# Will this change to a Trainium2 kernel pass its check?

The kernel runs 3 model parts in a row (pe, gru, lumina) on the 8 cores of one Trainium2 chip. It is written with Tile and Bass and kept as a source tree under src/, which a build step joins into one file. The check builds it, runs it in the instruction-level simulator with the race detector on, and compares the outputs with a reference. The source before the change passes.

## The change

~~~diff
--- a/src/common/banks.py
+++ b/src/common/banks.py
@@ -7,14 +7,14 @@
     ("v", (6,), "start", "qkv", ()),
     ("spare", (7,), "start", "qkv", ()),
     ("max", (0, 1, 2, 3), "qkv", "att", ("tile", "q", "k")),
-    ("mod", (5,), "att", "att", ()),
-    ("score", (4, 5), "att", "att", ("mod",)),
+    ("score", (4, 5), "att", "att", ()),
     ("out", (6, 7), "att", "att", ()),
     ("own", (2, 3), "wo", "wo", ()),
     ("wo", (0, 1, 2, 3), "wo", "wo", ("own",)),
     ("norm", (4, 5), "wo", "wo", ()),
+    ("mod", (7,), "wo", "up", ()),
     ("warm_wo", (6,), "wo", "wo", ()),
-    ("up", (0, 1, 2, 3, 6, 7, 4, 5), "up", "up", ()),
+    ("up", (0, 1, 2, 3, 6, 7, 4, 5), "up", "up", ("mod",)),
     ("down", (0, 1, 2, 3), "down", "down", ()),
     ("rows0", (4, 7), "gru_out", "gru_out", ()),
     ("gate_rx", (0, 1), "gru", "gru", ()),
--- a/src/common/norm.py
+++ b/src/common/norm.py
@@ -39,10 +39,14 @@
     m = root(k, banks[1], n, total, width, eps, ln, rstd)
     k.dve.after(k.act, m)
     k.dve.after(k.dve, centred[half])
-    m = k.dve.chain(nc.vector.tensor_mul(c, c, rstd.unsqueeze(1).broadcast_to([P, chunks, n])))
-    k.act.after(k.dve, m)
-    marks = [(line, affine(k, line, out[:, i], c[:, i], gain(i), bias(i))) for i, line in ((i, (k.dve, k.act)[i % 2]) for i in range(chunks))]
-    return marks[-2:]
+    scaled = [k.dve.mark(nc.vector.tensor_mul(c[:, a:b], c[:, a:b], rstd.unsqueeze(1).broadcast_to([P, half, n]))) for a, b in ((0, half), (half, chunks))]
+    marks = []
+    for line, rows, m in ((k.act, range(half), scaled[0]), (k.dve, range(half, chunks), scaled[1])):
+        line.after(k.dve, m)
+        for i in rows:
+            last = affine(k, line, out[:, i], c[:, i], gain(i), bias(i))
+        marks.append((line, last))
+    return marks
 def short_norm(k, x_mark, x, xb, c, sq, ln, rstd, chunks, n, width, eps, banks, out, gain, bias, idle, follow):
     nc, sb, half = k.nc, k.sb, chunks // 2
     wide = lambda column: column.unsqueeze(2).broadcast_to([P, column.shape[1], n])
--- a/src/lumina/load.py
+++ b/src/lumina/load.py
@@ -9,8 +9,9 @@
     w, sb = k.ins["lumina_w_o"], k.sb
     return [("l_w_o0", sb.l_w_o[:, 0], w[0:128, :]), ("l_w_o1", sb.l_w_o[0:64, 1], w[128:192, :])]
 def mod_weights(k):
-    src = rows(k, "lumina_w_mod")
-    return [(f"l_mod{i}", k.sb.l_w_mod[:, 4 * i : 4 * i + 4], src[:, 4 * i : 4 * i + 4]) for i in range(3)]
+    sb, src = k.sb, rows(k, "lumina_w_mod")
+    parts = ((sb.l_w_mod1, 768, 256), (sb.l_w_mod0, 0, 640), (sb.l_w_mod2, 640, 128), (sb.l_w_mod3, 1024, 128))
+    return [(f"l_mod{i}", dst[:, :, :], src[:, :, at : at + n]) for i, (dst, at, n) in enumerate(parts)]
 def mlp_weights(k):
     sb, out = k.sb, []
     for key, dst, name in (("l_gate", sb.l_w_gate, "lumina_w_gate"), ("l_up", sb.l_w_up, "lumina_w_up")):
--- a/src/lumina/mod.py
+++ b/src/lumina/mod.py
@@ -14,28 +14,28 @@
     k.pool.chain(nc.gpsimd.tensor_mul(sb.l_c0[:, :], sb.l_th[:, :], cond))
     k.pool.chain(nc.gpsimd.tensor_add(sb.l_c0[:, :], sb.l_c0[:, :], cond))
     return k.pool.mark(nc.gpsimd.tensor_scalar_mul(sb.l_silu[:, :], sb.l_c0[:, :], 0.5))
-class Columns:
-    def __init__(self, k, silu):
-        self.k, self.silu, self.next = k, silu, 0
-    def blocks(self, count):
-        k, sb = self.k, self.k.sb
-        k.pe.after(k.pool, self.silu)
-        for i in range(3):
-            k.stream.wait(k.pe, f"l_mod{i}")
-        for j in range(self.next, self.next + count):
-            for c in range(KC):
-                out, w = sb.bank(BANK)[:, j : j + 1], sb.l_w_mod[:, c, j * P : (j + 1) * P]
-                inst = k.nc.tensor.matmul(out, lhsT=w, rhs=sb.l_silu[:, c : c + 1], start=(c == 0), stop=(c == KC - 1))
-        self.next += count
-        self.mark = k.pe.mark(inst)
-    def add(self):
-        k, sb = self.k, self.k.sb
-        k.dve.after(k.pe, self.mark)
-        self.read = k.dve.mark(k.nc.vector.tensor_add(sb.l_modown[:, :], sb.bank(BANK)[:, 0:9], vectors.col(k, "lumina_b_mod", 0, 9)))
-def send(k, read, past):
-    for line, m in (*past, (k.dve, read)):
+def chunk(k, j, silu):
+    nc, sb = k.nc, k.sb
+    w, key, at = {5: (sb.l_w_mod2, "l_mod2", 0), 6: (sb.l_w_mod1, "l_mod0", 0), 7: (sb.l_w_mod1, "l_mod0", 1), 8: (sb.l_w_mod3, "l_mod3", 0)}.get(
+        j, (sb.l_w_mod0, "l_mod1", j)
+    )
+    k.pe.after(k.pool, silu)
+    k.stream.wait(k.pe, key)
+    for c in range(KC):
+        inst = nc.tensor.matmul(sb.bank(BANK)[:, j : j + 1], lhsT=w[:, c, at * P : (at + 1) * P], rhs=sb.l_silu[:, c : c + 1], start=(c == 0), stop=(c == KC - 1))
+    return inst
+def columns(k, silu, blocks):
+    for j in blocks:
+        inst = chunk(k, j, silu)
+    return k.pe.mark(inst)
+def send(k, mark, past):
+    for line, m in past:
         k.pool.after(line, m)
-    k.x.gather("mod", k.sb.l_mod[:, :, :], k.sb.l_modown[:, :])
+    nc, sb = k.nc, k.sb
+    k.dve.after(k.pe, mark)
+    k.pool.after(k.dve, read := k.dve.mark(nc.vector.tensor_add(sb.l_modown[:, :], sb.bank(BANK)[:, 0:9], vectors.col(k, "lumina_b_mod", 0, 9))))
+    k.x.gather("mod", sb.l_mod[:, :, :], sb.l_modown[:, :])
+    return read
 def gains(k):
     nc, sb = k.nc, k.sb
     k.x.arrived(k.dve, "mod")
--- a/src/lumina/plan.py
+++ b/src/lumina/plan.py
@@ -6,7 +6,10 @@
 ROWS = (
     ("l_w_qkv", W0, (P, 12, 576), BF, "down", "l_qkv"),
     ("l_w_o", W0 + 13824, (P, 2, 1536), BF, "down", "l_wo"),
-    ("l_w_mod", W_DN, (P, 12, 1152), BF, "start", "qkv"),
+    ("l_w_mod0", A0 + 29184, (P, 12, 640), BF, "wo", "wo"),
+    ("l_w_mod3", A0 + 44544, (P, 12, 128), BF, "wo", "wo"),
+    ("l_w_mod1", 4096, (P, 12, 256), BF, "att", "wo"),
+    ("l_w_mod2", A0 + 20736, (P, 12, 128), BF, "wo", "wo"),
     ("l_w_gate", W0 + 47616, (P, 12, 512), BF, "gru", "l_ff"),
     ("l_w_up", W0 + 59904, (P, 12, 512), BF, "gru", "l_ff"),
     ("l_w_down", W0 + 72192, (P, 4, 1536), BF, "gru", "l_down"),
--- a/src/pe/attention.py
+++ b/src/pe/attention.py
@@ -7,7 +7,6 @@
 SPARE = 9
 EARLY = 2
 LATER = (1, 3)
-COLUMNS = (2, 2, 2, 0, 3, 0)
 class State:
     def __init__(self, k):
         self.max_ring, self.score_ring = softmax.Pass(BANKS_MAX), softmax.Pass(BANKS_SCORE)
@@ -84,7 +83,7 @@
     k.pe.after(k.pool, p.blank)
     k.pe.after(k.act, n.copied[TILES - 1])
     return State(k)
-def run(k, p, s, columns):
+def run(k, p, s):
     for i in (1, 2):
         p.turns[i, 1].hold(k.pe)
     for which in range(2):
@@ -94,13 +93,9 @@
     maxes = s.maxes
     units = [unit for job in JOBS for unit in units_of(job)]
     later = {}
-    for call, count in zip(p.beside, COLUMNS):
+    for call in p.beside:
         maxes.pop(0)()
         call()
-        if count:
-            columns.blocks(count)
-    columns.add()
-    k.pe.after(k.dve, columns.read)
     beside = len(maxes)
     for i in range(len(units) + 2 + LATER[-1]):
         if i < len(units):
--- a/src/pe/layer.py
+++ b/src/pe/layer.py
@@ -26,30 +26,37 @@
     nc, sb = k.nc, k.sb
     loads = start(k)
     loads.x[TILES - 1].done(k.sp)
-    for key, out, in_ in (*lumina_load.mod_weights(k), *load.output_weights(k), *load.up_weights(k)):
+    for key, out, in_ in (*load.output_weights(k), *load.up_weights(k), *load.down_weights(k)[:4]):
         k.stream.push(key, out, in_)
     projected, s = first.run(k, loads)
     k.pe.after(k.act, projected.tables)
     k.cols = vectors.turn(k, loads.late, project.BANK_SPARE)
-    columns = mod.Columns(k, mod.condition(k, (k.pool, k.cols)))
-    attention.run(k, projected, s, columns)
-    down = load.down_weights(k)
-    for key, out, in_ in down[:4]:
-        k.stream.push(key, out, in_, [(k.pe, columns.mark)])
+    silu = mod.condition(k, (k.pool, k.cols))
+    attention.run(k, projected, s)
     k.sp.after(k.pe, projected.last)
     k.sp.after(k.pe, projected.turns[2, 0].turned)
     k.sp.after(k.dve, projected.turns[2, 0].raw)
     load.own_rows(k, loads.own)
-    for key, out, in_ in down[4:]:
+    for key, out, in_ in (*load.down_weights(k)[4:], *lumina_load.mod_weights(k)[:1]):
         k.stream.push(key, out, in_)
-    warm(k, attention.BANKS_SCORE[1], 12)
+    mod_loads = lumina_load.mod_weights(k)
+    k.x.departed(k.sp, k.x.sent)
+    for (key, out, in_), free in zip(mod_loads[1:3], ((k.pe, s.weighed[2, 1, 9]), (k.dve, s.divided[2, 1]))):
+        k.stream.push(key, out, in_, [free])
     x_mark = output.own_transposed(k, loads.own, (s.max_ring.read[s.max_ring.count - 1],) * 2)
-    for h in range(2):
-        k.pe.after(k.dve, s.divided[2, h])
-    h2 = output.run(k, x_mark, s, lambda i: warm(k, banks.of("warm_wo"), (5, 12)[i]))
+    k.stream.push(*mod_loads[3], [(k.dve, x_mark)])
+    warm(k, attention.BANKS_SCORE[1], 7)
+    def idle(i):
+        if i == 0:
+            k.pe.after(k.dve, s.divided[2, 1])
+            mod.columns(k, silu, (6, 7))
+            warm(k, banks.of("warm_wo"), 4)
+        else:
+            k.mod = mod.columns(k, silu, (0, 1, 2, 3, 4, 5, 8))
+            warm(k, banks.of("warm_wo"), 4)
+    h2 = output.run(k, x_mark, s, idle)
     tables.use(k, tables.GELU)
-    mod.send(k, columns.read, h2)
-    act, x2_mark = mlp.up(k, h2)
+    act, x2_mark = mlp.up(k, h2, (mod.BANK, mod.send(k, k.mod, h2)))
     tables.use(k, tables.GATES)
     for line in (k.act, k.dve):
         k.x.departed(line, k.x.sent)
--- a/src/pe/mlp.py
+++ b/src/pe/mlp.py
@@ -4,7 +4,7 @@
 from src.pe.plan import DN_HEAD
 HC = HIDDEN // P
 BANKS, BANKS_DOWN, BANKS_ROWS = banks.of("up"), banks.of("down"), banks.of("rows0")
-def up(k, ready):
+def up(k, ready, busy):
     nc, sb = k.nc, k.sb
     act = {}
     for line, mark in ready:
@@ -14,6 +14,7 @@
         if j % 4 == 0:
             k.stream.wait(k.pe, f"w_up{j // 4}")
         k.pe.after(k.act, act.get(j - 8))
+        k.pe.after(k.dve, busy[1] if BANKS[j % 8] == busy[0] else None)
         for c in range(KC):
             inst = nc.tensor.matmul(ps, lhsT=sb.w_up[:, j // 4, c, (j % 4) * P : (j % 4 + 1) * P], rhs=sb.pe_h2[:, c], start=(c == 0), stop=(c == KC - 1))
         k.act.after(k.pe, k.pe.mark(inst))
--- a/src/pe/plan.py
+++ b/src/pe/plan.py
@@ -6,7 +6,7 @@
     ("w_qkv", W_QKV, (P, 3, 8, P), BF, "start", "qkv"),
     ("w_o", W_O, (P, 8, 1024), BF, "start", "wo"),
     ("w_up", W_UP, (P, 8, 8, 512), BF, "start", "up"),
-    ("w_dn", W_DN, (P, DN_HEAD, 1024), BF, "att", "down"),
+    ("w_dn", W_DN, (P, DN_HEAD, 1024), BF, "start", "down"),
     ("w_dn_tail", W_DN + DN_HEAD * 2048, (P, 32 - DN_HEAD, 1024), BF, "att", "down"),
     ("pe_x", X_TILES, (P, 10, 1024), BF, "start", "qkv"),
     ("pe_hT", A0, (P, 8, 1280), BF, "start", "qkv"),
~~~

## Review

The diff moves w_dn to a "start" lifetime in src/pe/plan.py and places l_w_mod0 to l_w_mod3 at A0 offsets and at 4096 in src/lumina/plan.py. Starting from the src/pe/plan.py hunk: which tiles lie at A0, at 4096 and at W_DN, and between which phases is each one live?

~~~text
$ cat -n src/pe/plan.py | sed -n '1,60p'
1	from src.common.names import BF, F32, P
2	W_QKV, W_O, W_UP, W_DN, A0 = 4096, 10240, 26624, 92160, 157696
3	X_TILES = W_DN + 45056
4	DN_HEAD = 16
5	ROWS = (
6	    ("w_qkv", W_QKV, (P, 3, 8, P), BF, "start", "qkv"),
7	    ("w_o", W_O, (P, 8, 1024), BF, "start", "wo"),
8	    ("w_up", W_UP, (P, 8, 8, 512), BF, "start", "up"),
9	    ("w_dn", W_DN, (P, DN_HEAD, 1024), BF, "att", "down"),
10	    ("w_dn_tail", W_DN + DN_HEAD * 2048, (P, 32 - DN_HEAD, 1024), BF, "att", "down"),
11	    ("pe_x", X_TILES, (P, 10, 1024), BF, "start", "qkv"),
12	    ("pe_hT", A0, (P, 8, 1280), BF, "start", "qkv"),
13	    ("pe_hn", W_DN + 32768, (P, 4, 1024), BF, "start", "qkv"),
14	    ("pe_qb", A0 + 20736, (P, 2, 2, 512), BF, "start", "qkv"),
15	    ("pe_t1", A0 + 26624, (P, 2, 512), BF, "start", "qkv"),
16	    ("pe_t2", W_DN + 40960, (P, 2, 512), BF, "start", "qkv"),
17	    ("pe_cvb", A0 + 28672, (P, P), F32, "start", "qkv"),
18	    ("pe_qa", A0 + 29184, (P, 2, 1280), BF, "start", "att"),
19	    ("pe_ka", A0 + 34304, (P, 2, 1280), BF, "start", "att"),
20	    ("pe_va", A0 + 39424, (P, 10, 256), BF, "start", "att"),
21	    ("pe_cosT", A0 + 44544, (P, 1280), BF, "start", "qkv"),
22	    ("pe_sinT", A0 + 47104, (P, 1280), BF, "start", "qkv"),
23	    ("pe_mixall", A0 + 49664, (P, 8, 160), BF, "start", "wo"),
24	    ("v_bqkv", A0 + 53504, (1, 3, P), BF, "start", "qkv"),
25	    ("pe_angn", A0 + 52224, (P, 2, 10, 32), BF, "start", "qkv"),
26	    ("pe_angx", W_DN + 43008, (P, 8, 2, 32, 2), BF, "start", "qkv"),
27	    ("pe_PT0", A0, (P, 10, 512), BF, "att", "att"),
28	    ("pe_PT1", A0 + 10240, (P, 10, 512), BF, "att", "att"),
29	    ("pe_m2", A0 + 20480, (P, 2, 4, 2), F32, "att", "att"),
30	    ("pe_m1", A0 + 20608, (P, 2, 4), BF, "att", "att"),
31	    ("pe_ln", A0 + 20672, (P, 512), F32, "att", "att"),
32	    ("pe_rl", A0 + 22720, (P, 512), F32, "att", "att"),
33	    ("pe_mix", A0 + 24768, (P, 8, 160), BF, "att", "wo"),
34	    ("pe_xo", A0 + 44544, (P, 2, 1024), BF, "att", "att"),
35	    ("pe_xT", A0 + 52224, (P, 8, 160), BF, "att", "wo"),
36	    ("pe_x2", A0, (P, 8, 160), F32, "wo", "down"),
37	    ("pe_x2b", A0 + 5120, (P, 8, 160), BF, "wo", "wo"),
38	    ("pe_c", A0 + 7680, (P, 8, 160), F32, "wo", "wo"),
39	    ("pe_sq", A0 + 12800, (P, 8, 160), BF, "wo", "wo"),
40	    ("pe_h2", A0 + 15360, (P, 8, 160), BF, "wo", "up"),
41	    ("pe_rstd", A0 + 17920, (P, 2, 160), F32, "wo", "wo"),
42	    ("pe_hid", A0 + 29184, (P, 32, 160), BF, "up", "down"),
43	    ("pe_y0", A0 + 19200, (P, 8, 160), BF, "down", "l_att"),
44	    ("pe_y0n", A0 + 21760, (P, 2, 1024), BF, "down", "l_qkv"),
45	)
~~~

src/pe/plan.py puts w_qkv at 4096, pe_qa, pe_ka and pe_va from A0+29184 to A0+44544, pe_ln and pe_rl from A0+20672 to A0+24768, pe_xo at A0+44544. From the attention hunk, which removes the PE waits of the columns: what does PE still wait on before it writes the score and out banks, and which read is weighed[2, 1, 9] or divided[2, 1]?

~~~text
$ cat -n src/pe/attention.py | sed -n '1,80p'
1	from src.common import banks, softmax, tables
2	from src.common.names import AXIS, P
3	from src.pe.config import CHUNKS, SCALE, TILES
4	PIECES = ((0, 512), (512, 768))
5	BANKS_MAX, BANKS_SCORE, BANKS_OUT, BANKS_EARLY = banks.of("max")[::2], banks.of("score"), banks.of("out"), banks.of("tile")
6	JOBS = [(j, h) for j in range(len(CHUNKS)) for h in range(2)]
7	SPARE = 9
8	EARLY = 2
9	LATER = (1, 3)
10	COLUMNS = (2, 2, 2, 0, 3, 0)
11	class State:
12	    def __init__(self, k):
13	        self.max_ring, self.score_ring = softmax.Pass(BANKS_MAX), softmax.Pass(BANKS_SCORE)
14	        self.early_ring = softmax.Pass(BANKS_EARLY)
15	        self.rows, self.scored, self.weighed, self.inverse, self.divided = {}, {}, {}, {}, {}
16	        self.first, self.maxes, row = [], [], None
17	        for i, job in enumerate(JOBS):
18	            first, second, finish = max_units(k, self, job, self.early_ring if i < EARLY else self.max_ring)
19	            self.first += first if i < EARLY else []
20	            units = second if i < EARLY else first + second
21	            self.maxes += [units[0], *([row] if row else []), *units[1:]]
22	            row = finish
23	        self.maxes.append(row)
24	    def early(self, k, count):
25	        for _ in range(count):
26	            self.first.pop(0)()
27	def max_units(k, s, job, ring):
28	    sb, nc = k.sb, k.nc
29	    j, h = job
30	    _, _, t0, n, _, _ = CHUNKS[j]
31	    tiles = n // P
32	    m, marks = sb.pe_m1[:, h, 0:tiles], []
33	    def unit(t, i):
34	        k0, width = PIECES[i]
35	        softmax.max_unit(k, (ring, s.max_ring)[i], sb.pe_qa[:, h, t0 + t * P : t0 + (t + 1) * P], sb.pe_ka[:, h], k0, width, sb.pe_m2[:, h, t, i : i + 1])
36	        if (t, i) == (tiles - 1, 1):
37	            k.dve.after(*s.max_ring.read[s.max_ring.count - 1])
38	            marks.append(k.dve.mark(nc.vector.reduce_max(out=m, in_=sb.pe_m2[:, h, 0:tiles], axis=AXIS.X)))
39	    def finish():
40	        s.rows[job] = softmax.max_rows(k, m, marks[0], tiles, s.max_ring, sb.pe_qa[64:65, h, t0 : t0 + n], k.dve)
41	    return [lambda t=t: unit(t, 0) for t in range(tiles)], [lambda t=t: unit(t, 1) for t in range(tiles)], finish
42	def units_of(job):
43	    tiles = 512 // CHUNKS[job[0]][3]
44	    return [(job, t, tiles) for t in range(0, TILES, tiles)]
45	def score(k, s, job, t, tiles):
46	    sb, (j, h) = k.sb, job
47	    _, _, t0, n, _, _ = CHUNKS[j]
48	    probs = (sb.pe_PT0, sb.pe_PT1)[h]
49	    if t == 0:
50	        k.pe.after(k.dve, s.rows[job])
51	    free = (k.pe, s.weighed.get((j - 1, h, t + tiles - 1)))
52	    keys = [sb.pe_ka[:, h, u * P : (u + 1) * P] for u in range(t, t + tiles)]
53	    s.scored[job, t] = softmax.score_unit(k, s.score_ring, sb.pe_qa[:, h, t0 : t0 + n], keys, n, SCALE, probs[:, t : t + tiles, 0:n], free)
54	def value(k, s, job, t, tiles):
55	    sb, (j, h) = k.sb, job
56	    n = CHUNKS[j][3]
57	    probs = (sb.pe_PT0, sb.pe_PT1)[h]
58	    if t == 0:
59	        k.pe.after(k.dve, s.divided.get((j - 1, h)))
60	    for u in range(t, t + tiles):
61	        s.weighed[j, h, u] = softmax.value_unit(k, sb.bank(BANKS_OUT[h])[:, 0:n], sb.pe_va[:, u, h * P : h * P + P], probs[:, u, 0:n], s.scored[job, t], u == 0, u == TILES - 1)
62	def invert(k, s, job):
63	    sb, (j, h) = k.sb, job
64	    n = CHUNKS[j][3]
65	    mine, sums = softmax.halves(h == 1)
66	    k.act.after(k.pe, s.weighed[j, h, TILES - 1])
67	    k.act.after(k.dve, s.divided.get((j - 1, h)))
68	    k.act.chain(softmax.log(k, sb.pe_ln[mine, 0:n], sb.bank(BANKS_OUT[h])[sums, 0:n]))
69	    s.inverse[job] = k.act.mark(softmax.inverse(k, sb.pe_rl[mine, 0:n], sb.pe_ln[mine, 0:n]))
70	def divide(k, s, job):
71	    sb, (j, h) = k.sb, job
72	    _, _, _, n, each, own = CHUNKS[j]
73	    mine = softmax.halves(h == 1)[0]
74	    src = sb.bank(BANKS_OUT[h])[mine, 0:n].rearrange("p (c w) -> p c w", w=each)
75	    rec = sb.pe_rl[mine, 0:n].rearrange("p (c w) -> p c w", w=each)
76	    k.dve.after(k.act, s.inverse[job])
77	    s.divided[job] = k.dve.mark(k.nc.vector.tensor_mul(sb.pe_mix[mine, :, own : own + each], src, rec))
78	    if h == 1:
79	        k.pool.after(k.dve, s.divided[job])
80	        k.x.scatter(f"mix{j}", sb.pe_mixall[:, :, own : own + each], sb.pe_mix[:, :, own : own + each])
~~~

The lines show that score waits for s.rows on DVE, value waits on divided only for j above 0, weighed[2, 1, 9] is the last PE read of pe_va, and divided[2, 1] the DVE read of bank 7. Which PE waits stand between the entry to attention.run and the first score and value units, and in which order does divide run for h 0 and 1?

~~~text
$ cat -n src/pe/attention.py | sed -n '80,135p'
80	        k.x.scatter(f"mix{j}", sb.pe_mixall[:, :, own : own + each], sb.pe_mix[:, :, own : own + each])
81	def begin(k, p, n):
82	    for which in range(2):
83	        p.turns[0, which].hold(k.pe)
84	    k.pe.after(k.pool, p.blank)
85	    k.pe.after(k.act, n.copied[TILES - 1])
86	    return State(k)
87	def run(k, p, s, columns):
88	    for i in (1, 2):
89	        p.turns[i, 1].hold(k.pe)
90	    for which in range(2):
91	        k.pe.after(k.act, p.raw[2, which])
92	    k.pe.after(*s.early_ring.read[s.early_ring.count - 1])
93	    tables.use(k, tables.ATTENTION)
94	    maxes = s.maxes
95	    units = [unit for job in JOBS for unit in units_of(job)]
96	    later = {}
97	    for call, count in zip(p.beside, COLUMNS):
98	        maxes.pop(0)()
99	        call()
100	        if count:
101	            columns.blocks(count)
102	    columns.add()
103	    k.pe.after(k.dve, columns.read)
104	    beside = len(maxes)
105	    for i in range(len(units) + 2 + LATER[-1]):
106	        if i < len(units):
107	            score(k, s, *units[i])
108	        if i in p.late:
109	            p.late[i]()
110	        while maxes and len(maxes) > beside - (i + 1) * beside / (len(units) - SPARE):
111	            maxes.pop(0)()
112	        if 2 <= i < len(units) + 2:
113	            job, t, tiles = units[i - 2]
114	            k.pe.after(k.dve, p.values[2])
115	            value(k, s, job, t, tiles)
116	            if t + tiles == TILES:
117	                later[i + LATER[0]] = lambda job=job: invert(k, s, job)
118	                later[i + LATER[1]] = lambda job=job: divide(k, s, job)
119	        if i in later:
120	            later[i]()
121	    return s
~~~

The diff keeps vectors.turn(k, loads.late, project.BANK_SPARE), and banks.py gives the name spare to bank 7, which out also holds during attention. The PE wait on silu formerly stood inside attention.run. Which definitions and uses of turn, cols, BANK_SPARE, silu and condition does src hold?

~~~text
$ grep -rnE 'def turn|vectors\.turn|BANK_SPARE|k\.cols|def col\b|silu|def condition|of\("spare"\)|l_w_mod|l_th\b|l_c0' src
src/pe/first.py:15:        self.angles, self.fold, self.marks, self.tables = rope.Tables(k.sb.pe_angx, project.BANK_SPARE), project.Fold(), {}, {}
src/pe/first.py:27:    def turn(self, t):
src/pe/first.py:28:        norm.turn(self.k, self.n, t, banks.of("tile"), project.BANK_SPARE, IDLE.get(t, 0))
src/pe/first.py:77:    warm(k, project.BANK_SPARE, 3)
src/pe/first.py:137:        k.pe.after(k.pool, k.cols)
src/pe/first.py:138:        f.summed(2, 0, bank=project.BANK_SPARE)
src/pe/norm.py:30:def turn(k, s, t, banks, spare, idle):
src/pe/output.py:22:    k.dve.after(k.pool, k.cols)
src/pe/layer.py:33:    k.cols = vectors.turn(k, loads.late, project.BANK_SPARE)
src/pe/layer.py:34:    columns = mod.Columns(k, mod.condition(k, (k.pool, k.cols)))
src/pe/mlp.py:52:    def turn(self, chunks):
src/pe/project.py:4:BANK_Q, BANK_K, BANKS_TURN, BANK_V, BANK_SPARE = (banks.of(n) for n in ("q", "k", "pair", "v", "spare"))
src/gru/state.py:8:def turn_part(k, part, matrix, parity, first, last):
src/gru/state.py:33:def turn(k, g, s, zh, new, between):
src/common/tables.py:4:SILU = "silu_and_others"
src/common/rope.py:14:    def turn(self, k, jobs, spread):
src/common/vectors.py:28:def col(k, name, i=0, count=1):
src/common/vectors.py:49:def turn(k, batch, bank):
src/lumina/output.py:6:BANKS, BANKS_SUM, BANKS_NORM, BANK_SPARE = (banks.of(n) for n in ("part", "sum", "l_norm", "warm_wo2"))
src/lumina/output.py:27:    warm(k, BANK_SPARE, 3)
src/lumina/output.py:41:        consts.eps(k, EPS), BANKS_NORM, sb.l_h2[:, :, :], sb.l_g2[:, :], mod.vector(k, SHIFT_M, 0, KC), lambda i: warm(k, BANK_SPARE, (4, 8)[i]), gather,
src/lumina/mlp.py:8:    silu, hid = {}, {}
src/lumina/mlp.py:13:        k.pe.after(k.act, silu.get(j - 2))
src/lumina/mlp.py:19:        silu[j] = k.act.mark(nc.scalar.activation(out=sb.l_sg[:, j % 2], in_=gate, func=ACT.Silu))
src/lumina/mlp.py:24:        k.dve.after(k.act, silu[j])
src/lumina/project.py:48:def turn(k, i, mark):
src/lumina/plan.py:9:    ("l_w_mod", W_DN, (P, 12, 1152), BF, "start", "qkv"),
src/lumina/plan.py:13:    ("l_silu", 3264, (P, 12), BF, "start", "wo"),
src/lumina/plan.py:18:    ("l_th", 3776, (P, 12), F32, "start", "gru"),
src/lumina/plan.py:19:    ("l_c0", 3872, (P, 12), F32, "start", "gru"),
src/lumina/mod.py:8:def condition(k, cols):
src/lumina/mod.py:13:    k.pool.after(k.act, k.act.mark(nc.scalar.activation(out=sb.l_th[:, :], in_=cond, func=ACT.Tanh, scale=0.5)))
src/lumina/mod.py:14:    k.pool.chain(nc.gpsimd.tensor_mul(sb.l_c0[:, :], sb.l_th[:, :], cond))
src/lumina/mod.py:15:    k.pool.chain(nc.gpsimd.tensor_add(sb.l_c0[:, :], sb.l_c0[:, :], cond))
src/lumina/mod.py:16:    return k.pool.mark(nc.gpsimd.tensor_scalar_mul(sb.l_silu[:, :], sb.l_c0[:, :], 0.5))
src/lumina/mod.py:18:    def __init__(self, k, silu):
src/lumina/mod.py:19:        self.k, self.silu, self.next = k, silu, 0
src/lumina/mod.py:22:        k.pe.after(k.pool, self.silu)
src/lumina/mod.py:27:                out, w = sb.bank(BANK)[:, j : j + 1], sb.l_w_mod[:, c, j * P : (j + 1) * P]
src/lumina/mod.py:28:                inst = k.nc.tensor.matmul(out, lhsT=w, rhs=sb.l_silu[:, c : c + 1], start=(c == 0), stop=(c == KC - 1))
(43 lines in all)
~~~

Divide follows invert by later steps, h 0 before h 1 in JOBS, and src/pe/first.py line 137 makes PE wait for k.cols before a write to BANK_SPARE. Line 97 formerly zipped p.beside with six counts. From that hit: what do the closures in p.beside hold, how many are there, and which banks and waits do they use?

~~~text
$ cat -n src/pe/first.py | sed -n '66,145p'
66	    f.scale(2)
67	    f.turn(2)
68	    f.stats(4)
69	    f.scale(3)
70	    f.gain()
71	    f.turn(3)
72	    f.scale(4)
73	    f.stats(5)
74	    f.spread(0, 0, 1)
75	    f.stats(6)
76	    f.spread(0, 2, 3)
77	    warm(k, project.BANK_SPARE, 3)
78	    f.ready(0)
79	    f.product(0, 1)
80	    f.turn(4)
81	    f.product(0, 0)
82	    f.scale(5)
83	    f.turn(5)
84	    f.table(0)
85	    f.stats(7)
86	    f.spread(1, 0, 1)
87	    f.scale(6)
88	    f.turn(6)
89	    f.value_product(0, 0, 1)
90	    f.stats(8)
91	    f.spread(1, 2, 3)
92	    f.scale(7)
93	    f.turn(7)
94	    f.value_product(0, 2, 3)
95	    f.angled(0, 1)
96	    f.angled(0, 0)
97	    f.stats(9)
98	    f.scale(8)
99	    f.summed(0, 1)
100	    f.summed(0, 0, k.dve)
101	    f.table(1)
102	    f.spread(2, 0, 1, 2, 3)
103	    f.blank(8, 9)
104	    f.ready(1)
105	    f.product(1, 1)
106	    f.turn(8)
107	    f.scale(9)
108	    f.turn(9)
109	    f.angled(1, 1)
110	    f.product(1, 0)
111	    s = attention.begin(k, f.p, f.n)
112	    s.early(k, 2)
113	    f.summed(1, 1)
114	    f.table(2)
115	    f.ready(2)
116	    f.product(2, 1)
117	    f.angled(1, 0)
118	    s.early(k, 2)
119	    f.values(0)
120	    f.summed(1, 0)
121	    f.product(2, 0)
122	    f.angled(2, 1)
123	    s.early(k, 1)
124	    f.summed(2, 1)
125	    s.early(k, 1)
126	    f.value_product(1, 0, 1)
127	    s.early(k, 2)
128	    f.value_product(1, 2, 3)
129	    f.values(1)
130	    p = f.p
131	    k.norms, p.tables = f.n, f.tables[2]
132	    def value_product():
133	        f.value_product(2, 0, 1)
134	        p.last = f.marks[2]
135	    def queries():
136	        f.angled(2, 0)
137	        k.pe.after(k.pool, k.cols)
138	        f.summed(2, 0, bank=project.BANK_SPARE)
139	    none = lambda: None
140	    p.beside = (none, none, none, value_product, none, lambda: f.values(2))
141	    p.late = {0: queries}
142	    return p, s
~~~

p.beside holds exactly six entries, value_product fourth and f.values(2) sixth, and queries waits for k.cols at late step 0, before the first value unit at step 2; bank 7 keeps that guard. From the banks.py hunk: who held banks 4, 5, 6 and 7 before score and out, and who holds bank 7 beside mod in wo and up?

~~~text
$ cat -n src/common/banks.py | sed -n '1,60p'
1	from src.common.stages import STAGES
2	ROWS = (
3	    ("tile", (0, 1), "start", "qkv", ()),
4	    ("q", (2,), "start", "qkv", ()),
5	    ("k", (3,), "start", "qkv", ()),
6	    ("pair", (4, 5), "start", "qkv", ()),
7	    ("v", (6,), "start", "qkv", ()),
8	    ("spare", (7,), "start", "qkv", ()),
9	    ("max", (0, 1, 2, 3), "qkv", "att", ("tile", "q", "k")),
10	    ("mod", (5,), "att", "att", ()),
11	    ("score", (4, 5), "att", "att", ("mod",)),
12	    ("out", (6, 7), "att", "att", ()),
13	    ("own", (2, 3), "wo", "wo", ()),
14	    ("wo", (0, 1, 2, 3), "wo", "wo", ("own",)),
15	    ("norm", (4, 5), "wo", "wo", ()),
16	    ("warm_wo", (6,), "wo", "wo", ()),
17	    ("up", (0, 1, 2, 3, 6, 7, 4, 5), "up", "up", ()),
18	    ("down", (0, 1, 2, 3), "down", "down", ()),
19	    ("rows0", (4, 7), "gru_out", "gru_out", ()),
20	    ("gate_rx", (0, 1), "gru", "gru", ()),
21	    ("gate_z", (2, 3), "gru", "gru", ()),
22	    ("gate_h", (4,), "gru", "gru", ()),
23	    ("state", (5, 6), "down", "gru", ()),
24	    ("warm_gru", (7,), "gru", "gru", ()),
25	    ("shift", (7, 3), "gru", "gru", ("gate_z", "warm_gru")),
26	    ("angles", (1,), "gru", "gru", ("gate_rx",)),
27	    ("late", (1, 3), "gru", "gru_out", ("gate_rx", "gate_z", "shift", "angles")),
28	    ("norm_x", (0, 2), "gru_out", "l_in", ()),
29	    ("rows1_late", (5,), "gru_out", "l_in", ()),
30	    ("warm_in", (3,), "l_in", "l_in", ()),
31	    ("pack", (0, 1, 2), "l_qkv", "l_qkv", ()),
32	    ("mean", (3, 4, 5), "l_qkv", "l_qkv", ()),
33	    ("l_v", (6, 7), "l_qkv", "l_qkv", ()),
34	    ("l_score", (0, 1, 2), "l_att", "l_att", ()),
35	    ("l_max", (3, 4, 5), "l_att", "l_att", ()),
36	    ("l_out", (3, 4, 5), "l_att", "l_att", ("l_max",)),
37	    ("l_row", (6, 7), "l_att", "l_att", ()),
38	    ("warm_att", (7,), "l_att", "l_att", ("l_row",)),
39	    ("early", (7,), "l_att", "l_att", ("l_row", "warm_att")),
40	    ("part", (0, 1, 2, 6), "l_wo", "l_wo", ()),
41	    ("sum", (7, 0), "l_wo", "l_wo", ("part",)),
42	    ("rows1_early", (2,), "l_wo", "l_wo", ("part",)),
43	    ("l_norm", (3, 4), "l_wo", "l_wo", ()),
44	    ("warm_wo2", (5,), "l_wo", "l_wo", ()),
45	    ("gate", (0, 2), "l_ff", "l_ff", ()),
46	    ("gated", (1, 6), "l_ff", "l_ff", ()),
47	    ("part2", (3, 4, 5, 7), "l_down", "l_down", ()),
48	    ("sum2", (0, 6), "l_down", "l_down", ()),
49	    ("rows2", (1, 2), "l_down", "l_down", ()),
50	)
51	def checked(rows):
52	    stage, table = STAGES.index, {}
53	    for i, (name, banks, first, last, _) in enumerate(rows):
54	        for other, others, a, b, _ in rows[:i]:
55	            meet = stage(first) <= stage(b) and stage(a) <= stage(last) and set(banks) & set(others)
56	            assert not meet or other in rows[i][4], (other, name)
57	        table[name] = banks
58	    return table
59	TABLE = checked(ROWS)
60	def of(name):
~~~

Lines 3 to 17 of banks.py give 4 and 5 to pair, 7 to spare, out and, in stage up, up; before the change no row holds 7 in wo. From the plan hunks: which tiles are placed near W_DN, 4096 and A0+20736 to A0+47616, and with which stages?

~~~text
$ grep -rnE '^    \("[a-z_A-Z0-9]+", [A-Z0-9a-z_ +*]+, \(.*"(start|qkv|att|wo|up)"|^[A-Z0-9_, ]+ = .*(A0|W_DN|[0-9]{4})|def down_weights|STAGES =' src
src/pe/config.py:2:TOKENS, WIDTH, HIDDEN = 1280, 1024, 4096
src/pe/config.py:8:CHUNKS = ((0, 4, 0, 512, 64, 0), (4, 4, 512, 512, 64, 64), (8, 2, 1024, 256, 32, 128))
src/pe/plan.py:2:W_QKV, W_O, W_UP, W_DN, A0 = 4096, 10240, 26624, 92160, 157696
src/pe/plan.py:3:X_TILES = W_DN + 45056
src/pe/plan.py:6:    ("w_qkv", W_QKV, (P, 3, 8, P), BF, "start", "qkv"),
src/pe/plan.py:7:    ("w_o", W_O, (P, 8, 1024), BF, "start", "wo"),
src/pe/plan.py:8:    ("w_up", W_UP, (P, 8, 8, 512), BF, "start", "up"),
src/pe/plan.py:9:    ("w_dn", W_DN, (P, DN_HEAD, 1024), BF, "att", "down"),
src/pe/plan.py:10:    ("w_dn_tail", W_DN + DN_HEAD * 2048, (P, 32 - DN_HEAD, 1024), BF, "att", "down"),
src/pe/plan.py:11:    ("pe_x", X_TILES, (P, 10, 1024), BF, "start", "qkv"),
src/pe/plan.py:12:    ("pe_hT", A0, (P, 8, 1280), BF, "start", "qkv"),
src/pe/plan.py:13:    ("pe_hn", W_DN + 32768, (P, 4, 1024), BF, "start", "qkv"),
src/pe/plan.py:14:    ("pe_qb", A0 + 20736, (P, 2, 2, 512), BF, "start", "qkv"),
src/pe/plan.py:15:    ("pe_t1", A0 + 26624, (P, 2, 512), BF, "start", "qkv"),
src/pe/plan.py:16:    ("pe_t2", W_DN + 40960, (P, 2, 512), BF, "start", "qkv"),
src/pe/plan.py:17:    ("pe_cvb", A0 + 28672, (P, P), F32, "start", "qkv"),
src/pe/plan.py:18:    ("pe_qa", A0 + 29184, (P, 2, 1280), BF, "start", "att"),
src/pe/plan.py:19:    ("pe_ka", A0 + 34304, (P, 2, 1280), BF, "start", "att"),
src/pe/plan.py:20:    ("pe_va", A0 + 39424, (P, 10, 256), BF, "start", "att"),
src/pe/plan.py:21:    ("pe_cosT", A0 + 44544, (P, 1280), BF, "start", "qkv"),
src/pe/plan.py:22:    ("pe_sinT", A0 + 47104, (P, 1280), BF, "start", "qkv"),
src/pe/plan.py:23:    ("pe_mixall", A0 + 49664, (P, 8, 160), BF, "start", "wo"),
src/pe/plan.py:24:    ("v_bqkv", A0 + 53504, (1, 3, P), BF, "start", "qkv"),
src/pe/plan.py:25:    ("pe_angn", A0 + 52224, (P, 2, 10, 32), BF, "start", "qkv"),
src/pe/plan.py:26:    ("pe_angx", W_DN + 43008, (P, 8, 2, 32, 2), BF, "start", "qkv"),
src/pe/plan.py:27:    ("pe_PT0", A0, (P, 10, 512), BF, "att", "att"),
src/pe/plan.py:28:    ("pe_PT1", A0 + 10240, (P, 10, 512), BF, "att", "att"),
src/pe/plan.py:29:    ("pe_m2", A0 + 20480, (P, 2, 4, 2), F32, "att", "att"),
src/pe/plan.py:30:    ("pe_m1", A0 + 20608, (P, 2, 4), BF, "att", "att"),
src/pe/plan.py:31:    ("pe_ln", A0 + 20672, (P, 512), F32, "att", "att"),
src/pe/plan.py:32:    ("pe_rl", A0 + 22720, (P, 512), F32, "att", "att"),
src/pe/plan.py:33:    ("pe_mix", A0 + 24768, (P, 8, 160), BF, "att", "wo"),
src/pe/plan.py:34:    ("pe_xo", A0 + 44544, (P, 2, 1024), BF, "att", "att"),
src/pe/plan.py:35:    ("pe_xT", A0 + 52224, (P, 8, 160), BF, "att", "wo"),
src/pe/plan.py:36:    ("pe_x2", A0, (P, 8, 160), F32, "wo", "down"),
src/pe/plan.py:37:    ("pe_x2b", A0 + 5120, (P, 8, 160), BF, "wo", "wo"),
src/pe/plan.py:38:    ("pe_c", A0 + 7680, (P, 8, 160), F32, "wo", "wo"),
src/pe/plan.py:39:    ("pe_sq", A0 + 12800, (P, 8, 160), BF, "wo", "wo"),
src/pe/plan.py:40:    ("pe_h2", A0 + 15360, (P, 8, 160), BF, "wo", "up"),
src/pe/plan.py:41:    ("pe_rstd", A0 + 17920, (P, 2, 160), F32, "wo", "wo"),
(77 lines in all)
~~~

With the diff's offsets, the listing puts l_w_mod1 on w_qkv's bytes, l_w_mod0 on pe_qa, pe_ka and pe_va, l_w_mod2 on pe_ln and pe_rl, and l_w_mod3 on pe_xo; it did not show the placement check. From output.own_transposed and output.run in the layer hunk: which engine gives x_mark, and when is idle called?

~~~text
$ cat -n src/pe/output.py | sed -n '1,50p'
1	from src.common import banks, consts, norm, vectors
2	from src.common.names import ALU, P
3	from src.pe.config import EPS, KC, OWN, WIDTH
4	BANKS, BANKS_OWN, BANKS_NORM = banks.of("wo"), banks.of("own"), banks.of("norm")
5	def own_transposed(k, batch, free):
6	    nc, sb = k.nc, k.sb
7	    batch.done(k.pe)
8	    for half in range(2):
9	        ps = sb.bank_bf(BANKS_OWN[half])[:, 0 : 4 * OWN].rearrange("p (k t) -> p k t", k=4)
10	        k.pe.after(*free[half])
11	        for i in range(4):
12	            c = 4 * half + i
13	            nc.tensor.transpose(ps[:, i, 0:P], sb.pe_xo[:, 0, c * P : (c + 1) * P], sb.k_ident[:, :])
14	            inst = nc.tensor.transpose(ps[:, i, P:OWN], sb.pe_xo[0:32, 1, c * P : (c + 1) * P], sb.k_ident[0:32, 0:32])
15	        k.dve.after(k.pe, k.pe.mark(inst))
16	        mark = k.dve.mark(nc.vector.tensor_copy(sb.pe_xT[:, 4 * half : 4 * half + 4], ps))
17	    return mark
18	def run(k, x_mark, attention, idle):
19	    nc, sb = k.nc, k.sb
20	    bias = sb.v_bols[:, :].unsqueeze(2).broadcast_to([P, KC, OWN])
21	    k.dve.after(k.dve, x_mark)
22	    k.dve.after(k.pool, k.cols)
23	    for h in range(2):
24	        k.dve.after(k.pe, attention.weighed[2, h, 9])
25	    added = k.dve.mark(nc.vector.tensor_tensor(out=sb.pe_x2[:, :, :], in0=sb.pe_xT[:, :, :], in1=bias, op=ALU.add))
26	    for j in range(3):
27	        k.x.arrived(k.pe, f"mix{j}")
28	    for i in range(2):
29	        k.stream.wait(k.pe, f"w_o{i}")
30	    k.pe.after(k.dve, x_mark)
31	    read, parts = {}, []
32	    for m in range(KC):
33	        ps = sb.bank(BANKS[m % 4])[:, 0:OWN]
34	        k.pe.after(k.dve, read.get(m - 4))
35	        for r in range(KC):
36	            inst = nc.tensor.matmul(ps, lhsT=sb.w_o[:, r, m * P : (m + 1) * P], rhs=sb.pe_mixall[:, r], start=(r == 0), stop=(r == KC - 1))
37	        k.dve.after(k.pe, k.pe.mark(inst))
38	        k.dve.after(k.dve, added)
39	        read[m] = k.dve.mark(
40	            nc.vector.scalar_tensor_tensor(out=sb.pe_x2[:, m], in0=ps, scalar=vectors.col(k, "pe_ls_a", m), in1=sb.pe_x2[:, m], op0=ALU.mult, op1=ALU.add)
41	        )
42	        k.act.after(k.dve, read[m])
43	        parts.append((sb.pe_x2b[:, m], k.act, k.act.mark(nc.scalar.copy(sb.pe_x2b[:, m], sb.pe_x2[:, m]))))
44	    k.wo_done = k.pe.n
45	    return norm.feature_norm(
46	        k, sb.pe_x2[:, :, :], read[KC - 1], parts, sb.pe_c[:, :, :], sb.pe_sq[:, :, :], sb.pe_rstd[:, 1], sb.pe_rstd[:, 0], KC, OWN, WIDTH,
47	        consts.eps(k, EPS), BANKS_NORM, sb.pe_h2[:, :, :], lambda i: vectors.col(k, "pe_g_m", i), lambda i: vectors.col(k, "pe_b_m", i), idle,
48	    )
~~~

x_mark is a DVE mark taken after the PE reads of pe_xo, so l_w_mod3 waits for its bytes; output.run calls idle through norm.feature_norm. The diff reorders stream pushes and adds a k.x.departed on SP and l_mod waits before w_up. Where do push, wait, departed, gather and scatter live?

~~~text
$ grep -rnE 'class |def (push|wait|departed|arrived|gather|scatter|after|mark|chain|down_weights|up_weights|output_weights|own_rows|warm)\b|departed\(|stream\.(wait|push)|x\.sent' src/common
src/common/warm.py:1:def warm(k, bank, count):
src/common/arena.py:16:class Arena:
src/common/lines.py:1:class Line:
src/common/lines.py:7:    def mark(self, inst):
src/common/lines.py:11:    def chain(self, inst):
src/common/lines.py:15:    def after(self, line, value):
src/common/lines.py:19:class Batch:
src/common/stream.py:2:class Stream:
src/common/stream.py:8:    def push(self, key, out, in_, free=(), most=LANES):
src/common/stream.py:21:    def wait(self, line, key):
src/common/stream.py:25:    def arrived(self, line, i):
src/common/results.py:2:class Rows:
src/common/results.py:13:    def arrived(self, k, line):
src/common/rope.py:2:class Tables:
src/common/rope.py:29:class Turn:
src/common/exchange.py:1:class Exchange:
src/common/exchange.py:14:    def gather(self, key, dst, src, behind=None):
src/common/exchange.py:16:    def scatter(self, key, dst, src, behind=None):
src/common/exchange.py:18:    def arrived(self, line, key):
src/common/exchange.py:23:    def departed(self, line, sent):
src/common/softmax.py:2:class Pass:
~~~

The grep places push, wait and a lane limit in src/common/stream.py lines 2 to 25, and gather, scatter and departed in src/common/exchange.py. Since PE now waits for l_mod keys before the older w_up keys: how are lanes and counts assigned in push, what must be met before a lane is reused, and can wait meet another key's increment?

~~~text
$ cat -n src/common/stream.py | sed -n '1,40p'
1	LANES = 6
2	class Stream:
3	    def __init__(self, tc, sp):
4	        self.sp = sp
5	        self.sems = [tc.alloc_semaphore(f"stream_{i}") for i in range(LANES)]
6	        self.count = 0
7	        self.at = {}
8	    def push(self, key, out, in_, free=(), most=LANES):
9	        i, lane = self.count, self.count % LANES
10	        if i >= most:
11	            self.arrived(self.sp, i - most)
12	        for line, mark in free:
13	            self.sp.after(line, mark)
14	        self.sp.e.dma_start(out=out, in_=in_).then_inc(self.sems[lane], 16)
15	        self.at[key] = i
16	        self.count += 1
17	    def pieces(self, key, parts, free=(), most=LANES):
18	        for i, (out, in_) in enumerate(parts):
19	            self.push((key, i), out, in_, free, most)
20	        self.at[key] = self.count - 1, len(parts)
21	    def wait(self, line, key):
22	        last, count = self.at[key] if isinstance(self.at[key], tuple) else (self.at[key], 1)
23	        for i in range(max(last - count + 1, last - LANES + 1), last + 1):
24	            self.arrived(line, i)
25	    def arrived(self, line, i):
26	        lane, value = i % LANES, 16 * (i // LANES + 1)
27	        name = f"stream_{lane}"
28	        if line.seen.get(name, 0) < value:
29	            line.e.wait_ge(self.sems[lane], value)
30	            line.seen[name] = value
~~~

From the seventh on, a push with the default limit first waits on SP for the push six places earlier, so one lane's increments are serialised and a higher value covers the older keys; wait order on PE is harmless. The diff adds k.x.departed(k.sp, k.x.sent) after attention. In src/common/exchange.py: which semaphores and engine do scatter and gather use, and can the departed count be met by a later transfer?

~~~text
$ cat -n src/common/exchange.py | sed -n '1,60p'
1	class Exchange:
2	    def __init__(self, tc, nc):
3	        self.tc, self.nc = tc, nc
4	        self.left, self.sent = tc.alloc_semaphore("exchange_left"), 0
5	        self.came = {}
6	    def send(self, key, dst, src, behind=None, **pattern):
7	        if behind:
8	            self.arrived(*behind)
9	        sem = self.tc.alloc_semaphore(f"came_{key}")
10	        self.nc.gpsimd.remote_dma_broadcast_einops(dst, src, sem, self.left, **pattern)
11	        self.sent += self.nc.gpsimd.remote_dma_broadcast_local_sem_inc
12	        self.came[key] = (sem, 16)
13	        return self.sent
14	    def gather(self, key, dst, src, behind=None):
15	        return self.send(key, dst, src, behind, repeat="R p f -> S p R f")
16	    def scatter(self, key, dst, src, behind=None):
17	        return self.send(key, dst, src, behind, rearrange="R p S f -> S p R f")
18	    def arrived(self, line, key):
19	        sem, value = self.came[key]
20	        if line.seen.get(key, 0) < value:
21	            line.e.wait_ge(sem, value)
22	            line.seen[key] = value
23	    def departed(self, line, sent):
24	        if line.seen.get("left", 0) < sent:
25	            line.e.wait_ge(self.left, sent)
26	            line.seen["left"] = sent
~~~

The departed count on SP precedes the l_mod1 push, whose key PE must wait for before the sum that releases the mod gather, so no later increment can meet it. From the norm hunk: which marks order the centred halves, idle calls and two scaling writes, and which lines use affine's operands?

~~~text
$ cat -n src/common/norm.py | sed -n '1,72p'
1	from src.common.names import ACT, ALU, P
2	def affine(k, line, out, x, scale, shift):
3	    if line is k.act:
4	        return line.mark(k.nc.scalar.activation(out=out, in_=x, func=ACT.Identity, scale=scale, bias=shift))
5	    return line.mark(k.nc.vector.tensor_scalar(out=out, in0=x, scalar1=scale, scalar2=shift, op0=ALU.mult, op1=ALU.add))
6	def sums(k, parts, bank, n):
7	    ps = k.sb.bank(bank)[:, 0:n]
8	    for i, (part, line, mark) in enumerate(parts):
9	        k.pe.after(line, mark)
10	        inst = k.nc.tensor.matmul(ps, lhsT=k.sb.k_ones[:, :], rhs=part, start=(i == 0), stop=(i == len(parts) - 1))
11	    return k.pe.mark(inst)
12	def root(k, bank, n, mark, width, eps, ln, rstd):
13	    nc = k.nc
14	    k.act.after(k.pe, mark)
15	    m = k.act.mark(nc.scalar.activation(out=ln, in_=k.sb.bank(bank)[:, 0:n], func=ACT.Ln, scale=1.0 / width, bias=eps))
16	    k.act.after(k.act, m)
17	    m = k.act.mark(nc.scalar.activation(out=rstd, in_=ln, func=ACT.Exp, scale=-0.5))
18	    return m
19	def feature_norm(k, x, x_mark, parts, c, sq, ln, rstd, chunks, n, width, eps, banks, out, gain, bias, idle=None):
20	    nc, sb = k.nc, k.sb
21	    total = sums(k, parts, banks[0], n)
22	    mean = sb.bank(banks[0])[:, 0:n].unsqueeze(1).broadcast_to([P, chunks, n])
23	    k.dve.after(k.pe, total)
24	    k.dve.after(k.dve, x_mark)
25	    half, squares, centred = chunks // 2, [], {}
26	    for a, b in ((0, half), (half, chunks)):
27	        centred[a] = k.dve.mark(
28	            nc.vector.scalar_tensor_tensor(out=c[:, a:b], in0=mean[:, a:b], scalar=-1.0 / width, in1=x[:, a:b], op0=ALU.mult, op1=ALU.add)
29	        )
30	    if idle:
31	        idle(0)
32	    for a, b in ((0, half), (half, chunks)):
33	        k.act.after(k.dve, centred[a])
34	        m = k.act.mark(nc.scalar.activation(out=sq[:, a:b], in_=c[:, a:b], func=ACT.Square))
35	        squares += [(sq[:, i], k.act, m) for i in range(a, b)]
36	    total = sums(k, squares, banks[1], n)
37	    if idle:
38	        idle(1)
39	    m = root(k, banks[1], n, total, width, eps, ln, rstd)
40	    k.dve.after(k.act, m)
41	    k.dve.after(k.dve, centred[half])
42	    m = k.dve.chain(nc.vector.tensor_mul(c, c, rstd.unsqueeze(1).broadcast_to([P, chunks, n])))
43	    k.act.after(k.dve, m)
44	    marks = [(line, affine(k, line, out[:, i], c[:, i], gain(i), bias(i))) for i, line in ((i, (k.dve, k.act)[i % 2]) for i in range(chunks))]
45	    return marks[-2:]
46	def short_norm(k, x_mark, x, xb, c, sq, ln, rstd, chunks, n, width, eps, banks, out, gain, bias, idle, follow):
47	    nc, sb, half = k.nc, k.sb, chunks // 2
48	    wide = lambda column: column.unsqueeze(2).broadcast_to([P, column.shape[1], n])
49	    row = lambda ap, count=chunks: ap.unsqueeze(1).broadcast_to([P, count, n])
50	    total = sums(k, [(xb[:, i], k.dve, x_mark - 1) for i in range(chunks)], banks[0], n)
51	    idle(0)
52	    k.dve.after(k.pe, total)
53	    k.dve.after(k.dve, x_mark)
54	    centred = k.dve.chain(nc.vector.scalar_tensor_tensor(out=c, in0=row(sb.bank(banks[0])[:, 0:n]), scalar=-1.0 / width, in1=x, op0=ALU.mult, op1=ALU.add))
55	    k.act.after(k.dve, centred)
56	    squared = k.act.mark(nc.scalar.activation(out=sq, in_=c, func=ACT.Square))
57	    total = sums(k, [(sq[:, i], k.act, squared) for i in range(chunks)], banks[1], n)
58	    idle(1)
59	    m = root(k, banks[1], n, total, width, eps, ln, rstd)
60	    k.dve.after(k.act, squared)
61	    k.dve.chain(nc.vector.tensor_mul(c, c, wide(gain)))
62	    k.dve.after(k.act, m)
63	    for i, part in enumerate((slice(0, half), slice(half, chunks))):
64	        k.dve.chain(nc.vector.tensor_mul(c[:, part], c[:, part], row(rstd, half)))
65	        follow(i, k.dve.mark(nc.vector.tensor_add(out[:, part], c[:, part], wide(bias[:, part]))))
~~~

The norm lines show that DVE marks both centred halves, that idle(0) follows the first sum and idle(1) the second, and that each affine line waits for its half. Still open: who waits on k.wo_done, taken at output.py line 44 before the l_w_mod1 reads, and which tile follows at 4096. Does the changed kernel pass the check?

## Verdict

1. The change moves the modulation matmuls from attention into the two norm idles, in bank 7, and loads their weights over dead projection and attention tiles.
2. Overlaps in src/pe/plan.py: l_w_mod0 on pe_qa, pe_ka, pe_va; weighed[2,1,9] is the last PE read (attention.py 61). l_w_mod2 on pe_ln and pe_rl; divided[2,1] follows inverse (76-77). l_w_mod3 on pe_xo; x_mark follows both transposed halves (output.py 13-17). l_w_mod1 on w_qkv; SP waits for projected.last.
3. Lost PE waits: s.rows on DVE still precedes score (50), and queries waits for k.cols (first.py 137) before bank 7 is reused.
4. Bank 7: idle(0) waits for divided[2,1]; up waits for the DVE sum before its bank 7 write.
5. Streams: push serialises each lane (stream.py 10-14), so the later keys may be awaited first. SP departed precedes the l_mod1 push, which PE awaits before the mod gather, so exchange_left meets no later increment. No cycle appears.
6. Norm: DVE waits for root and centred; ACT and DVE each wait for their scaled half; both last marks return.
7. Open: the next tile at 4096 and the users of k.wo_done (output.py 44), which precedes the l_w_mod1 reads; also the unread placement check over the w_dn bytes. A load at 4096 guarded by k.wo_done alone would race. This weighs most, but a pass is likely.

Forecast: passes.

## The check

~~~text
tile_stack_pe_gru_lumina.py: 47 modules, 2092 lines
Relative error of output 0 in the simulator: 2.944e-03
Relative error of output 1 in the simulator: 4.073e-03
Relative error of output 2 in the simulator: 4.555e-03
1 passed
~~~

## What the pass rests on

The check answers the question with a pass, all three outputs within 5e-03, but leaves the 4096 question open. Who waits on k.wo_done, and which plan rows follow l_w_mod1 at 4096 to 10240?

~~~text
$ grep -rnE 'wo_done|W0 =|W0,|, (4096|W_QKV|W_O)\b|W_QKV|W_O\b|x_mark\)|mod_loads|busy' src
src/main.py:19:        self.up_done, self.wo_done, self.down_done, self.cols, self.mod, self.norms, self.send_free = {}, 0, 0, 0, 0, None, 0
src/pe/config.py:2:TOKENS, WIDTH, HIDDEN = 1280, 1024, 4096
src/pe/output.py:21:    k.dve.after(k.dve, x_mark)
src/pe/output.py:30:    k.pe.after(k.dve, x_mark)
src/pe/output.py:44:    k.wo_done = k.pe.n
src/pe/layer.py:42:    mod_loads = lumina_load.mod_weights(k)
src/pe/layer.py:44:    for (key, out, in_), free in zip(mod_loads[1:3], ((k.pe, s.weighed[2, 1, 9]), (k.dve, s.divided[2, 1]))):
src/pe/layer.py:47:    k.stream.push(*mod_loads[3], [(k.dve, x_mark)])
src/pe/layer.py:66:    entry = gru_layer.Entry(k, gru_layer.small_loads(k, [(k.pe, k.wo_done)]))
src/pe/mlp.py:7:def up(k, ready, busy):
src/pe/mlp.py:17:        k.pe.after(k.dve, busy[1] if BANKS[j % 8] == busy[0] else None)
src/pe/plan.py:2:W_QKV, W_O, W_UP, W_DN, A0 = 4096, 10240, 26624, 92160, 157696
src/pe/plan.py:6:    ("w_qkv", W_QKV, (P, 3, 8, P), BF, "start", "qkv"),
src/pe/plan.py:7:    ("w_o", W_O, (P, 8, 1024), BF, "start", "wo"),
src/gru/plan.py:3:W0 = 4096
src/gru/plan.py:6:    ("g_w_in", W0, (P, 6, 2304), BF, "down", "gru"),
src/common/norm.py:24:    k.dve.after(k.dve, x_mark)
src/common/norm.py:57:    k.dve.after(k.dve, x_mark)
src/lumina/config.py:2:TOKENS, WIDTH, HIDDEN = 256, 1536, 4096
src/lumina/output.py:28:    k.dve.after(k.dve, x_mark)
src/lumina/plan.py:3:W0 = 68608
src/lumina/plan.py:7:    ("l_w_qkv", W0, (P, 12, 576), BF, "down", "l_qkv"),
src/lumina/plan.py:11:    ("l_w_mod1", 4096, (P, 12, 256), BF, "att", "wo"),
~~~

g_w_in follows at 4096 from stage down, k.wo_done is waited on by small_loads at layer.py line 66, and line 47 gives the l_w_mod3 push the x_mark guard. From those lines: what stands ahead of the l_w_mod3 push on SP, and where are pe_xo's readers emitted relative to it?

~~~text
$ cat -n src/pe/layer.py | sed -n '24,80p'
24	    return loads
25	def run(k):
26	    nc, sb = k.nc, k.sb
27	    loads = start(k)
28	    loads.x[TILES - 1].done(k.sp)
29	    for key, out, in_ in (*load.output_weights(k), *load.up_weights(k), *load.down_weights(k)[:4]):
30	        k.stream.push(key, out, in_)
31	    projected, s = first.run(k, loads)
32	    k.pe.after(k.act, projected.tables)
33	    k.cols = vectors.turn(k, loads.late, project.BANK_SPARE)
34	    silu = mod.condition(k, (k.pool, k.cols))
35	    attention.run(k, projected, s)
36	    k.sp.after(k.pe, projected.last)
37	    k.sp.after(k.pe, projected.turns[2, 0].turned)
38	    k.sp.after(k.dve, projected.turns[2, 0].raw)
39	    load.own_rows(k, loads.own)
40	    for key, out, in_ in (*load.down_weights(k)[4:], *lumina_load.mod_weights(k)[:1]):
41	        k.stream.push(key, out, in_)
42	    mod_loads = lumina_load.mod_weights(k)
43	    k.x.departed(k.sp, k.x.sent)
44	    for (key, out, in_), free in zip(mod_loads[1:3], ((k.pe, s.weighed[2, 1, 9]), (k.dve, s.divided[2, 1]))):
45	        k.stream.push(key, out, in_, [free])
46	    x_mark = output.own_transposed(k, loads.own, (s.max_ring.read[s.max_ring.count - 1],) * 2)
47	    k.stream.push(*mod_loads[3], [(k.dve, x_mark)])
48	    warm(k, attention.BANKS_SCORE[1], 7)
49	    def idle(i):
50	        if i == 0:
51	            k.pe.after(k.dve, s.divided[2, 1])
52	            mod.columns(k, silu, (6, 7))
53	            warm(k, banks.of("warm_wo"), 4)
54	        else:
55	            k.mod = mod.columns(k, silu, (0, 1, 2, 3, 4, 5, 8))
56	            warm(k, banks.of("warm_wo"), 4)
57	    h2 = output.run(k, x_mark, s, idle)
58	    tables.use(k, tables.GELU)
59	    act, x2_mark = mlp.up(k, h2, (mod.BANK, mod.send(k, k.mod, h2)))
60	    tables.use(k, tables.GATES)
61	    for line in (k.act, k.dve):
62	        k.x.departed(line, k.x.sent)
63	    gru_layer.prefetch(k, lumina_load.projection_weights(k))
64	    lumina_layer.prefetch_early(k)
65	    k.gains = mod.gains(k)
66	    entry = gru_layer.Entry(k, gru_layer.small_loads(k, [(k.pe, k.wo_done)]))
67	    angles = lumina_layer.Angles(k)
68	    return mlp.down(k, act, x2_mark, entry.chunk), entry, angles
~~~

SP waits for departed and divided[2, 1] before line 47, while line 46 emits the PE transposes after both; besides x_mark, those lines show no wait of SP on them. The g_w_in guard is not shown there, only gru_layer.prefetch at line 63. Which mark guards the g_w_in push, and which lines set up_done?

~~~text
$ grep -rnE 'up_done|def prefetch|g_w_in|def small_loads|send_free' src
src/main.py:19:        self.up_done, self.wo_done, self.down_done, self.cols, self.mod, self.norms, self.send_free = {}, 0, 0, 0, 0, None, 0
src/pe/mlp.py:23:            k.up_done[j // 4] = k.pe.n
src/gru/layer.py:5:def prefetch(k, between):
src/gru/layer.py:6:    up = k.up_done
src/gru/layer.py:10:def small_loads(k, free):
src/gru/plan.py:6:    ("g_w_in", W0, (P, 6, 2304), BF, "down", "gru"),
src/gru/steps.py:21:    calls = [lambda c=c: by_gate(k, sb.pe_y0[:, c, x0 : x0 + 2 * SEQ], sb.g_w_in[:, c], gates, out, c == 0, False) for c in range(KC)]
src/gru/steps.py:66:        k.stream.wait(k.pe, f"g_w_in{i}")
src/gru/load.py:4:    return [(f"g_w_in{i}", k.sb.g_w_in[:, 3 * i : 3 * i + 3], src[:, 3 * i : 3 * i + 3]) for i in range(2)]
src/lumina/reduce.py:9:    k.x.departed(line, k.send_free)
src/lumina/layer.py:2:def prefetch_early(k):
src/lumina/layer.py:4:        k.stream.push(key, out, in_, [(k.pe, k.up_done[7])])
src/lumina/layer.py:5:def prefetch_late(k):
src/lumina/mlp.py:29:    k.send_free = k.x.sent
~~~

src/gru/layer.py line 6 takes up_done, set at mlp.py line 23 as a later PE mark, so g_w_in likely waits past the l_w_mod1 reads; its push was not read. For a patch on the x_mark guard: which lines name the race detector's error classes?

~~~text
$ grep -rnE 'RaceCondition|vector.?clock|happens.?before|race.?detect' lib/concourse
(library or docs, not printed)
~~~

The grep pointed to race_detector.pyi lines 41 to 54 and timeline_sim.py line 193, which name the error classes; it did not show how two accesses are judged unordered. The patch takes only the x_mark wait from line 47 of src/pe/layer.py. Does the check then report a race between the l_w_mod3 load and the reads of pe_xo?

l_w_mod3 starts at A0+44544, the start of pe_xo, which the PE transposes of output.py lines 13 and 14 read. DVE's x_mark copy waits for both halves, so the SP wait on x_mark at layer.py line 47 orders those reads before the load. Without it SP has waited for departed and divided[2, 1], which do not cover the transposes, emitted later on PE. The load should then be unordered with a transpose, and the race detector should stop the run.

~~~diff
--- a/src/pe/layer.py
+++ b/src/pe/layer.py
@@ -44,7 +44,7 @@
     for (key, out, in_), free in zip(mod_loads[1:3], ((k.pe, s.weighed[2, 1, 9]), (k.dve, s.divided[2, 1]))):
         k.stream.push(key, out, in_, [free])
     x_mark = output.own_transposed(k, loads.own, (s.max_ring.read[s.max_ring.count - 1],) * 2)
-    k.stream.push(*mod_loads[3], [(k.dve, x_mark)])
+    k.stream.push(*mod_loads[3])
     warm(k, attention.BANKS_SCORE[1], 7)
     def idle(i):
         if i == 0:
~~~

The check likely fails in the run with a RaceCondition between the l_w_mod3 DMA write on SP's queue and a PE transpose that reads pe_xo, not with wrong values or a build refusal.

~~~text
tile_stack_pe_gru_lumina.py: 47 modules, 2092 lines
E   concourse.bass_interp.WorkerRaceCondition: Worker process crashed during simulation: 1 (exit code 1), 2 (exit code 1), 3 (exit code 1), 4 (exit code 1), 5 (exit code 1), 6 (exit code 1), 7 (exit code 1), 8 (exit code 1)
E   Worker 1 raised bass_rust.RaceCondition: Single-core race (core 0)
E   WRITE(timed_kernel/l_w_mod3_178) without proper synchronization with prior op READ(timed_kernel/pe_xo_145) which is PE instruction #491, but this WRITE is only synchronized with PE instructions through #490. The current op is SDMA packets on HWDGE queue of SP (qSPDynamicHW) engines 0,1,2,3,4,5,6,7,8,9,10,11,12,13,14,15 (#53 on engine 0).
E   Prior Instruction I-1480 :  PE Matmult wait:S[batch_own]>=32 out=[dt.bfloat16@psum_banks_set+2048:[[8192, 128], [1, 128]]] in=[dt.bfloat16@timed_kernel/k_mats_101_set:[[512, 128], [1, 128]], dt.bfloat16@timed_kernel/pe_xo_145_set:[[2048, 128], [1, 128]]] start_tensor_calc=True stop_tensor_calc=True is_transpose=True tile_size=(128, 128) tile_position=(0, 0)  layer=timed_kernel
E   Current Instruction I-1501 :  SP DMACopy wait:S[stream_3]>=48 out=[dt.bfloat16@timed_kernel/l_w_mod3_178_set:[[1536, 128], [128, 12], [1, 128]]] in=[dt.bfloat16@lumina_w_mod_set+1024:[[1152, 128], [147456, 12], [1, 128]]] queue=qSPDynamicHW mode=Copy oob_is_err=True cce_op=AluOpType.bypass single_packet=False ant_dge_precooked=True  update:S[stream_3]+=16 layer=timed_kernel
E   Prior READ AP: PhysicalAccessPattern(ap=[[2048, 128], [1, 128]], offset=0, dtype=dt.bfloat16, dynamic_ap_info=None, memref='timed_kernel/pe_xo_145', memsetref='timed_kernel/pe_xo_145_set', shape_register=None, bass_ap=None)
E   Current WRITE AP: PhysicalAccessPattern(ap=[[1536, 128], [128, 12], [1, 128]], offset=0, dtype=dt.bfloat16, dynamic_ap_info=None, memref='timed_kernel/l_w_mod3_178', memsetref='timed_kernel/l_w_mod3_178_set', shape_register=None, bass_ap=None)
E   Shadow view of prior READ:683
E   Shadow view of current WRITE:737
E   Prior Instruction Traceback:
E     File "test_sim_stack_pe_gru_lumina.py", line 1161, in test_tile_stack_pe_gru_lumina
E       _rtest()
E     File "test_sim_stack_pe_gru_lumina.py", line 867, in test_tile_stack_pe_gru_lumina
E       _ret = tile_stack_pe_gru_lumina_kernel(tc, ins, outs)
E     File "src/main.py:36, in tile_stack_pe_gru_lumina_kernel
E       schedule__run(k)
E     File "src/schedule.py:15, in schedule__run
E       schedule__stages(k)
E     File "src/schedule.py:20, in schedule__stages
E       y, entry, angles = pe_layer__run(k)
E     File "src/pe/layer.py:46, in pe_layer__run
E       x_mark = pe_output__own_transposed(k, loads.own, (s.max_ring.read[s.max_ring.count - 1],) * 2)
E     File "src/pe/output.py:13, in pe_output__own_transposed
E       nc.tensor.transpose(ps[:, i, 0:common_names__P], sb.pe_xo[:, 0, c * common_names__P : (c + 1) * common_names__P], sb.k_ident[:, :])
E   Current Instruction Traceback:
E     File "test_sim_stack_pe_gru_lumina.py", line 1161, in test_tile_stack_pe_gru_lumina
E       _rtest()
E     File "test_sim_stack_pe_gru_lumina.py", line 867, in test_tile_stack_pe_gru_lumina
E       _ret = tile_stack_pe_gru_lumina_kernel(tc, ins, outs)
E     File "src/main.py:36, in tile_stack_pe_gru_lumina_kernel
E       schedule__run(k)
E     File "src/schedule.py:15, in schedule__run
E       schedule__stages(k)
E     File "src/schedule.py:20, in schedule__stages
E       y, entry, angles = pe_layer__run(k)
E     File "src/pe/layer.py:47, in pe_layer__run
E       k.stream.push(*mod_loads[3])
E     File "src/common/stream.py:14, in push
E       self.sp.e.dma_start(out=out, in_=in_).then_inc(self.sems[lane], 16)
E   caused by RuntimeError: in instruction I-1501: OpDebugInfo(OpDebugInfoData { op_name: None, tensorizer_id: None, filename: Some("tile_stack_pe_gru_lumina.py"), lineno: Some(119), bass_funcname: Some("common_stream__Stream.push"), kernel_name: Some("test_tile_stack_pe_gru_lumina:timed_kernel"), 
E   (The other workers' errors are in this exception's `raised`, and on stderr.)
1 failed
~~~

## Why

In src/lumina/plan.py and src/pe/plan.py, l_w_mod3 and pe_xo both start at A0+44544. PE transposes read pe_xo in src/pe/output.py, lines 13 and 14; DVE copies each half after its PE mark, and x_mark is the mark of the second copy. At src/pe/layer.py line 47, SP waits for x_mark before it queues the load, and that version passed. With this wait alone removed, RaceCondition named the l_w_mod3 write against PE instruction #491, a read of pe_xo, with synchronization only through #490. These runs do not isolate the guards of the other three weight tiles, bank 7 or exchange_left.

In these runs, the load into bytes of an earlier tile held with SP waiting for a mark that followed that tile's reads, and raced when that wait was gone.

Read before the verdict: src/pe/plan.py:1-60, src/pe/attention.py:1-80, src/pe/attention.py:80-135, src/pe/first.py:66-145, src/common/banks.py:1-60, src/pe/output.py:1-50, src/common/stream.py:1-40, src/common/exchange.py:1-60, src/common/norm.py:1-72.
